# Will this change to a Trainium2 kernel pass its check?

The kernel runs 3 model parts in a row (mamba780, stable3, mt5d) on the 8 cores of one Trainium2 chip. It is written with Tile and Bass and kept as a source tree under src/, which a build step joins into one file. The check builds it, runs it in the instruction-level simulator with the race detector on, and compares the outputs with a reference. The source before the change passes.

## The change

~~~diff
--- a/src/main.py
+++ b/src/main.py
@@ -23,9 +23,5 @@
         for loads in (mamba_plan.small_loads, stable_plan.small_loads):
             for name, pieces in loads(k):
                 k.stream.start(name, pieces, "scalar")
-        consts.make(k)
-        consts.make_late(k)
-        schedule.mamba(k)
-        schedule.stable(k)
-        schedule.mt5(k)
+        schedule.run(k)
 
--- a/src/mamba780/inproj.py
+++ b/src/mamba780/inproj.py
@@ -1,23 +1,28 @@
 from src.common import pe
 from src.common.base import F32, FN, P
-from src.mamba780.config import CC, HEADS, KC, PIECE, T, UC
+from src.mamba780.config import CC, HEADS, KC, PIECE, PIECES, T, UC
 def steps(k):
     ps = k.bank(6, (P, HEADS), F32, "m_ps_dt")
     pe.chain(k, ps[:], [(k["m_ht"][:, c, :], k["m_wdt"][:, c, :]) for c in range(KC)])
     return ps
-def project(k, ps, name, chunks):
-    for c in range(KC):
-        for m in range(chunks):
-            opens = c == 0 and m % 4 == 0
-            weight = k[f"{name}{c // PIECE}"][:, c % PIECE, m * P : (m + 1) * P]
-            k.nc.tensor.matmul(ps[:, m, :], weight, k["m_ht"][:, c, :], start=opens, stop=c == KC - 1, skip_group_check=True)
+class Projection:
+    def __init__(self, k, name, bank, chunks):
+        self.k, self.name, self.chunks = k, name, chunks
+        self.ps = k.bank(bank, (P, chunks, T), F32, "ps_" + name)
+    def add(self, n):
+        k, weight = self.k, self.k[f"{self.name}{n}"]
+        for c in range(PIECE):
+            for m in range(self.chunks):
+                opens = n == 0 and c == 0 and m % 4 == 0
+                closes = n == PIECES - 1 and c == PIECE - 1
+                k.nc.tensor.matmul(self.ps[:, m, :], weight[:, c, m * P : (m + 1) * P], k["m_ht"][:, n * PIECE + c, :], start=opens, stop=closes, skip_group_check=True)
 def channels(k):
-    ps = k.bank(0, (P, UC, T), F32, "m_ps_u")
-    project(k, ps, "m_wu", UC)
-    k.nc.scalar.copy(k["m_ut"][:, :2, 3 : 3 + T], ps[:, :2, :])
-    k.nc.vector.tensor_copy(k["m_ut"][:, 2:, 3 : 3 + T], ps[:, 2:, :])
+    return Projection(k, "m_wu", 0, UC)
 def gate(k):
-    ps = k.bank(2, (P, CC, T), F32, "m_ps_z")
-    project(k, ps, "m_wz", CC)
-    k.nc.scalar.activation(out=k["m_gate"][:], in_=ps[:], func=FN.Silu)
+    return Projection(k, "m_wz", 2, CC)
+def keep_channels(k, u):
+    k.nc.scalar.copy(k["m_ut"][:, 4:, 3 : 3 + T], u.ps[:, 4:, :])
+    k.nc.vector.tensor_copy(k["m_ut"][:, :4, 3 : 3 + T], u.ps[:, :4, :])
+def keep_gate(k, z):
+    k.nc.scalar.activation(out=k["m_gate"][:], in_=z.ps[:], func=FN.Silu)
 
--- a/src/mamba780/norm.py
+++ b/src/mamba780/norm.py
@@ -1,25 +1,27 @@
 from src.common import pe
-from src.common.base import ALU, BF16, F32, FN, P, spread
+from src.common.base import ALU, BF16, F32, P, spread
 from src.common.norms import rms_scale
-from src.mamba780.config import CC, CH, D, EPS, HEADS, KC, T, TAPS, UC
-def vectors(k):
-    nc = k.nc
+from src.mamba780.config import CC, EPS, HEADS, KC, T, TAPS, UC
+def spread_vectors(k):
     ps = k.bank(3, (P, 3 * HEADS), F32, "m_ps_vec")
     pe.chain(k, ps[:], [(k["ones"][:1, :], k["m_small"][:])])
-    nc.vector.tensor_copy(k["m_vec"][:], ps[:])
+    k.nc.vector.tensor_copy(k["m_vec"][:], ps[:])
+def diagonals(k):
+    nc = k.nc
     for half in range(2):
         rows = slice(64 * half, 64 * half + 64)
-        nc.vector.tensor_copy(k["m_scol"][rows, :], k["m_vec"][rows, 2 * HEADS + half :: 2])
-    col = k.bank(7, (P, 2, 512), BF16, "m_ps_col")
+        nc.gpsimd.tensor_copy(k["m_scol"][rows, :], k["m_vec"][rows, 2 * HEADS + half :: 2])
+    col = k.bank(7, (P, UC, TAPS), BF16, "m_ps_tap")
     for m in range(UC):
-        pe.flip(k, col[:, 0, TAPS * m : TAPS * m + TAPS], k["m_taps"][:, m * P : (m + 1) * P])
-    pe.flip(k, col[:, 1, :CC], k["m_go"][:])
-    nc.vector.tensor_copy(k["m_tcol"][:], col[:, 0, : UC * TAPS].rearrange("p (m j) -> p m j", j=TAPS))
-    nc.vector.tensor_copy(k["m_gcol"][:], col[:, 1, :CC])
+        pe.flip(k, col[:, m, :], k["m_taps"][:, m * P : (m + 1) * P])
+    nc.vector.tensor_copy(k["m_tcol"][:], col[:])
     for m in range(UC):
         nc.gpsimd.tensor_tensor(out=k["m_diag"][:, m], in0=spread(k["ident"][:], 1, TAPS), in1=spread(k["m_tcol"][:, m], 2, P), op=ALU.mult)
     nc.gpsimd.tensor_tensor(out=k["m_sdiag"][:], in0=spread(k["ident"][:], 1, CC), in1=spread(k["m_scol"][:], 2, P), op=ALU.mult)
-    nc.gpsimd.memset(k["m_ut"][:, :, :3], 0.0)
+def gain_columns(k):
+    col = k.bank(7, (P, CC), BF16, "m_ps_go")
+    pe.flip(k, col[:], k["m_go"][:])
+    k.nc.vector.tensor_copy(k["m_gcol"][:], col[:])
 def norm(k):
     nc = k.nc
     rms_scale(k, k["m_scale"][:], k["m_x"][:], k["m_junk"][:], EPS)
--- a/src/mamba780/outproj.py
+++ b/src/mamba780/outproj.py
@@ -33,7 +33,7 @@
         nc.vector.bn_stats(out=stat[:, 6 * n : 6 * n + 6], in_=out[:, a:b])
 def hand_over(k, every):
     exchange.gather(k, every[:].bitcast(F32), k["m_out"][FIRST:].bitcast(F32))
-    pe.warm(k, 4, k["m_mg"][:].rearrange("p c t -> p (c t)"), WARM)
+    pe.warm(k, 4, k["m_out"][:, :OUT], 2 * WARM)
 def store(k, every):
     first, out = k["m_first"], k.outs[0].rearrange("p (r n) -> p r n", r=8)
     k.nc.gpsimd.dma_start(out=out[FIRST:], in_=every[:, :, :OUT])
--- a/src/mamba780/plan.py
+++ b/src/mamba780/plan.py
@@ -6,21 +6,21 @@
     ("m_xs", (P, OUT), BF16, "boot", "mamba_out"),
     ("m_small", (1, 3 * HEADS), BF16, "boot", "mamba_in"),
     ("m_ga", (P, KC), BF16, "boot", "mamba_norm"),
-    ("m_go", (CC, P), BF16, "boot", "mamba_in"),
-    ("m_taps", (TAPS, UC * P), BF16, "boot", "mamba_in"),
+    ("m_go", (CC, P), BF16, "boot", "mamba_mix"),
+    ("m_taps", (TAPS, UC * P), BF16, "boot", "mamba_decay"),
     ("m_wdt", (P, KC, HEADS), BF16, "boot", "mamba_in"),
-    *((f"m_wu{n}", (P, PIECE, UC * P), BF16, "boot", "mamba_in") for n in range(PIECES)),
-    *((f"m_wz{n}", (P, PIECE, CH), BF16, "boot", "mamba_in") for n in range(PIECES)),
+    *((f"m_wu{n}", (P, PIECE, UC * P), BF16, "boot", "mamba_decay") for n in range(PIECES)),
+    *((f"m_wz{n}", (P, PIECE, CH), BF16, "boot", "mamba_mix") for n in range(PIECES)),
     ("m_wo", (P, CC, D), BF16, "boot", "mamba_out"),
     ("m_junk", (P, D), BF16, "mamba_norm", "mamba_norm"),
     ("m_xn", (P, D), BF16, "mamba_norm", "mamba_norm"),
     ("m_scale", (P, 1), F32, "mamba_norm", "mamba_norm"),
-    ("m_ht", (P, KC, T), BF16, "mamba_norm", "mamba_in"),
+    ("m_ht", (P, KC, T), BF16, "mamba_norm", "mamba_mix"),
     ("m_vec", (P, 3 * HEADS), F32, "mamba_norm", "mamba_decay"),
     ("m_gcol", (P, CC), F32, "mamba_norm", "mamba_mix"),
-    ("m_tcol", (P, UC, TAPS), BF16, "mamba_norm", "mamba_in"),
+    ("m_tcol", (P, UC, TAPS), BF16, "mamba_norm", "mamba_decay"),
     ("m_diag", (P, UC, TAPS, P), BF16, "mamba_norm", "mamba_conv"),
-    ("m_scol", (P, CC), F32, "mamba_norm", "mamba_in"),
+    ("m_scol", (P, CC), F32, "mamba_norm", "mamba_decay"),
     ("m_sdiag", (P, CC, P), BF16, "mamba_norm", "mamba_mix"),
     ("m_ut", (P, UC, T + 4), BF16, "boot", "mamba_conv"),
     ("m_gate", (P, CC, T), F32, "mamba_in", "mamba_mix"),
@@ -52,10 +52,11 @@
     yield "m_ga", one(i["mamba780_g_a"][:].rearrange("(p c) -> p c", p=P))
     yield "m_wdt", one(i["mamba780_w_dt"][:, :].rearrange("(p c) n -> p c n", p=P))
     yield "m_wz0", one(wz[:, parts[0], :])
+    taps = i["mamba780_taps"]
     for n, part in enumerate(parts):
         yield f"m_wu{n}", [(at[:, :, :CH], wu[:, part, ds(pid * CH, CH)]), (at[:, :, CH:], wu[:, part, 8 * CH :])]
-    taps = i["mamba780_taps"]
-    yield "m_taps", [(at[:, :CH], taps[:, ds(pid * CH, CH)]), (at[:, CH:], taps[:, 8 * CH :])]
+        if n == 0:
+            yield "m_taps", [(at[:, :CH], taps[:, ds(pid * CH, CH)]), (at[:, CH:], taps[:, 8 * CH :])]
     for n, part in enumerate(parts[1:]):
         yield f"m_wz{n + 1}", one(wz[:, part, :])
     yield "m_go", one(i["mamba780_g_o"][:].rearrange("(c p) -> c p", p=P))
--- a/src/schedule.py
+++ b/src/schedule.py
@@ -1,5 +1,5 @@
-from src.common import pe
-from src.common.base import F32, P
+from src.common import consts, pe
+from src.common.base import ENGINE, F32, P
 from src.mamba780 import conv, decay, inproj
 from src.mamba780 import mix as mamba_mix
 from src.mamba780 import norm as mamba_norm
@@ -15,23 +15,32 @@
     "mt5_self", "mt5_cross", "mt5_ffn", "end",
 ]
 def mamba(k):
-    pe.warm(k, 7, k["ones"][:], 36)
+    pe.warm(k, 7, k["ones"][:], 20)
     swap = mamba_out.open_exchange(k)
     k.enter("mamba_norm")
     mamba_norm.norm(k)
     k.enter("mamba_in")
-    dt = inproj.steps(k)
-    mamba_norm.vectors(k)
+    mamba_norm.spread_vectors(k)
+    steps = inproj.steps(k)
+    u, z = inproj.channels(k), inproj.gate(k)
+    z.add(0)
     k.enter("mamba_decay")
-    decay.step_sizes(k, dt)
+    decay.step_sizes(k, steps)
+    u.add(0)
+    mamba_norm.diagonals(k)
     decay.fades(k)
-    inproj.channels(k)
-    inproj.gate(k)
+    u.add(1)
+    u.add(2)
+    inproj.keep_channels(k, u)
     k.enter("mamba_conv")
+    z.add(1)
     conv.conv(k)
     k.enter("mamba_mix")
     mamba_mix.links(k)
     mamba_mix.values(k)
+    z.add(2)
+    inproj.keep_gate(k, z)
+    mamba_norm.gain_columns(k)
     mamba_mix.mix(k)
     k.enter("mamba_out")
     mamba_out.shares(k, swap)
@@ -47,17 +56,28 @@
     k.enter("stable_pairs")
     qkv.query(k)
     values.clear_pad(k)
+    k.enter("stable_t0")
     mix = k.bank(7, (P, HEADS * B), F32, "s_ps_mix")
-    for t in range(TILES):
-        k.enter(f"stable_t{t}")
+    first = [scores.products(k, 0, a) for a in range(2)]
+    scores.sums(k, 0, 0, first[0])
+    qkv.key_and_value(k)
+    scores.sums(k, 0, 1, first[1])
+    scores.softmax(k, 0)
+    for t in range(1, TILES + 1):
+        if t < TILES:
+            k.enter(f"stable_t{t}")
+            first = [scores.products(k, t, 0)]
+        values.weights(k, t - 1)
+        if t < TILES:
+            first.append(scores.products(k, t, 1))
+            for a in range(2):
+                scores.sums(k, t, a, first[a])
+        values.turn(k, t - 1)
+        if t < TILES:
+            scores.softmax(k, t)
+        values.mix(k, t - 1, mix)
         if t == 1:
             mamba_out.store(k, k["s_y0"])
-        s = scores.scores(k, t)
-        if t == 0:
-            qkv.key_and_value(k)
-        scores.softmax(k, t, s)
-        values.weights(k, t)
-        values.mix(k, t, mix)
     values.finish(k, mix)
     k.enter("stable_out")
     stable_out.send(k)
@@ -73,4 +93,11 @@
     cross.run(k)
     k.enter("mt5_ffn")
     ffn.run(k)
+def run(k):
+    with k.tc.manual_schedule(engines={ENGINE.PE, ENGINE.Activation, ENGINE.DVE, ENGINE.Pool}):
+        consts.make(k)
+        consts.make_late(k)
+        mamba(k)
+        stable(k)
+        mt5(k)
 
--- a/src/stable3/norm.py
+++ b/src/stable3/norm.py
@@ -42,7 +42,7 @@
             else:
                 nc.vector.tensor_scalar(out=out, in0=in_, scalar1=gain, scalar2=bias, op0=ALU.mult, op1=ALU.add)
 def plain_row(k):
-    nc, x = k.nc, k["s_x2"]
-    nc.gpsimd.tensor_copy(x[:, :WIDE].rearrange("p (r n) -> p r n", n=OUT), k["s_y0"][:, :, :OUT])
-    nc.gpsimd.tensor_copy(x[:, WIDE:], x[:, : D - WIDE])
+    act, x = k.nc.scalar, k["s_x2"]
+    act.copy(x[:, :WIDE].rearrange("p (r n) -> p r n", n=OUT), k["s_y0"][:, :, :OUT])
+    act.copy(x[:, WIDE:], x[:, : D - WIDE])
 
--- a/src/stable3/plan.py
+++ b/src/stable3/plan.py
@@ -7,9 +7,9 @@
     ("s_g", (2 * KC, P), BF16, "boot", "stable_norm"),
     ("s_turn", (1, 2 * TURN), BF16, "boot", "stable_norm"),
     ("s_wq", (P, KC, CH), BF16, "boot", "stable_pairs"),
-    ("s_wk", (P, KC, CH), BF16, "mamba_hand", "stable_t0"),
+    ("s_wk", (P, KC, CH), BF16, "stable_norm", "stable_t0"),
     ("s_wv", (P, KC, CH), BF16, "stable_norm", "stable_t0"),
-    *((f"s_k{t}{a}", (P, HALF, E), BF16, "stable_norm", f"stable_t{t}") for t in range(TILES) for a in range(2)),
+    *((f"s_k{t}{a}", (P, HALF, E), BF16, ("boot", "mamba_hand")[a] if t == 0 else "stable_norm", f"stable_t{t}") for t in range(TILES) for a in range(2)),
     *((f"s_v{t}{a}", (P, FILLED), BF16, "stable_norm" if t < 2 else "stable_t1", f"stable_t{t}") for t in range(TILES) for a in range(2)),
     ("s_wo", (E, 32, CH), BF16, "stable_t1", "stable_out"),
     ("s_gb", (P, 2, KC), F32, "mamba_norm", "stable_norm"),
@@ -37,13 +37,15 @@
 ]
 def loads(k):
     i = k.ins
-    for n in "qkv":
-        yield f"s_w{n}", [(at[:], i[f"stable3_w_{n}"][:, :].rearrange("(c p) n -> p c n", p=P))]
     past = i["stable3_k_past"].rearrange("b h s e -> (b h) s e").rearrange("(t p) s e -> t p s e", p=P)
     keys = [(f"s_k{t}{a}", [(at[:], past[t, :, a * HALF : (a + 1) * HALF, :])]) for t in range(TILES) for a in range(2)]
+    new = [(f"s_w{n}", [(at[:], i[f"stable3_w_{n}"][:, :].rearrange("(c p) n -> p c n", p=P))]) for n in "qkv"]
     past = i["stable3_v_past"].rearrange("b h (p i) e -> (b h p) (i e)", i=GROUP).rearrange("(o p) n -> p o n", p=P)
     values = [(f"s_v{n // 2}{n % 2}", [(at[:], past[:, n * BLOCK : (n + 1) * BLOCK, :])]) for n in range(2 * TILES)]
-    yield from keys[:4]
+    yield new[0]
+    yield from keys[:2]
+    yield from new[1:]
+    yield from keys[2:4]
     yield from values[:2]
     yield from keys[4:]
     yield from values[2:]
--- a/src/stable3/scores.py
+++ b/src/stable3/scores.py
@@ -1,24 +1,22 @@
 from src.common import pe
 from src.common.base import ALU, AX, F32, FN, P, spread
 from src.stable3.config import E, HALF, RUN, SCALE
-def scores(k, t):
-    nc = k.nc
-    q = spread(k["s_q"][:, t, :], 1, HALF)
-    for a in range(2):
-        prod = k[f"s_prod{a}"]
-        nc.vector.tensor_tensor(out=prod[:], in0=k[f"s_k{t}{a}"][:], in1=q, op=ALU.mult)
-        ps = k.bank(2 * a, (P, 2, 512), F32, "s_ps_s")
-        part = HALF // 2
-        for g in range(2):
-            rows = prod[:, g * part : (g + 1) * part]
-            out = ps[:, g, : part * RUN].rearrange("p (s e) -> p s e", e=RUN)
-            pe.chain(k, out, [(k["ident"][:], rows[:, :, e : e + RUN]) for e in range(0, E, RUN)])
-        sums = k["s_s"][:, t, a * HALF : (a + 1) * HALF].rearrange("p (g s) -> p g s", g=2)
-        nc.vector.tensor_reduce(out=sums, in_=ps[:, :, : part * RUN].rearrange("p g (s e) -> p g s e", e=RUN), axis=AX.X, op=ALU.add)
-    return k["s_s"][:, t, :]
-def softmax(k, t, s):
+def products(k, t, a):
+    prod, part = k[f"s_prod{a}"], HALF // 2
+    k.nc.vector.tensor_tensor(out=prod[:], in0=k[f"s_k{t}{a}"][:], in1=spread(k["s_q"][:, t, :], 1, HALF), op=ALU.mult)
+    ps = k.bank(2 * a, (P, 2, 512), F32, "s_ps_s")
+    for g in range(2):
+        rows = prod[:, g * part : (g + 1) * part]
+        out = ps[:, g, : part * RUN].rearrange("p (s e) -> p s e", e=RUN)
+        pe.chain(k, out, [(k["ident"][:], rows[:, :, e : e + RUN]) for e in range(0, E, RUN)])
+    return ps
+def sums(k, t, a, ps):
+    part = HALF // 2
+    out = k["s_s"][:, t, a * HALF : (a + 1) * HALF].rearrange("p (g s) -> p g s", g=2)
+    k.nc.vector.tensor_reduce(out=out, in_=ps[:, :, : part * RUN].rearrange("p g (s e) -> p g s e", e=RUN), axis=AX.X, op=ALU.add)
+def softmax(k, t):
     nc, soft = k.nc, k["s_soft"][:, t]
-    new = k["s_new"][:, t : t + 1]
+    s, new = k["s_s"][:, t, :], k["s_new"][:, t : t + 1]
     top, shift, total, fresh = (soft[:, n : n + 1] for n in range(4))
     nc.vector.tensor_reduce(out=top, in_=s, axis=AX.X, op=ALU.max)
     nc.vector.tensor_scalar(out=shift, in0=top, scalar1=new, scalar2=-SCALE, op0=ALU.max, op1=ALU.mult)
--- a/src/stable3/values.py
+++ b/src/stable3/values.py
@@ -3,18 +3,17 @@
 from src.stable3.config import BLOCK, E, FILLED, GROUP, HEADS, S
 def weights(k, t):
     nc, soft = k.nc, k["s_soft"][:, t]
-    inverse = soft[:, 4:5]
-    pm = k[f"s_pm{t % 2}"]
-    p = k["s_p"][:, t, :].rearrange("m (p i) -> m i p", i=GROUP)
+    inverse, p = soft[:, 4:5], k["s_p"][:, t, :]
+    nc.vector.tensor_scalar(out=p, in0=p, scalar1=inverse, scalar2=None, op0=ALU.mult)
+    out = k[f"s_pm{t % 2}"][:].rearrange("m i (g p) -> m i g p", g=GROUP)
     mask = spread(spread(k["octet"][:], 1, GROUP), 3, S // GROUP)
-    out = pm[:].rearrange("m i (g p) -> m i g p", g=GROUP)
-    nc.vector.tensor_scalar(out=k["s_p"][:, t, :], in0=k["s_p"][:, t, :], scalar1=inverse, scalar2=None, op0=ALU.mult)
-    nc.vector.tensor_tensor(out=out, in0=spread(p, 2, GROUP), in1=mask, op=ALU.mult)
+    nc.vector.tensor_tensor(out=out, in0=spread(p.rearrange("m (p i) -> m i p", i=GROUP), 2, GROUP), in1=mask, op=ALU.mult)
+    nc.vector.tensor_scalar(out=k["s_vs"][:, t, :E], in0=k["s_vn"][:, t, :], scalar1=soft[:, 3:4], scalar2=inverse, op0=ALU.mult, op1=ALU.mult)
+def turn(k, t):
     ps = k.bank(4 + t % 2, (P, GROUP, P), BF16, "s_ps_pt")
     for i in range(GROUP):
-        pe.flip(k, ps[:, i, :], pm[:, i, :])
-    nc.scalar.copy(k[f"s_pt{t % 2}"][:], ps[:])
-    nc.vector.tensor_scalar(out=k["s_vs"][:, t, :E], in0=k["s_vn"][:, t, :], scalar1=soft[:, 3:4], scalar2=inverse, op0=ALU.mult, op1=ALU.mult)
+        pe.flip(k, ps[:, i, :], k[f"s_pm{t % 2}"][:, i, :])
+    k.nc.scalar.copy(k[f"s_pt{t % 2}"][:], ps[:])
 def mix(k, t, ps):
     pe.chain(k, ps[:, t * P : (t + 1) * P], [(k["s_vs"][:, t, :], k["ident"][:])], first=t == 0, last=False)
     pt = k[f"s_pt{t % 2}"]
~~~

## Review

No result has been printed yet. The change wraps the compute in manual_schedule and moves tile lifetimes in the two plans. What does src/main.py set up around the replaced lines: which pools, streams and scheduling modes surround the calls to consts, mamba, stable and mt5?

~~~text
$ cat -n src/main.py | sed -n '1,60p'
1	from contextlib import ExitStack
2	from src import schedule
3	from src.common import consts
4	from src.common.arena import Arena
5	from src.common.kernel import Kernel
6	from src.common.stream import Stream
7	from src.mamba780 import config as mamba_config
8	from src.mamba780 import plan as mamba_plan
9	from src.mt5d import config as mt5_config
10	from src.mt5d import plan as mt5_plan
11	from src.stable3 import config as stable_config
12	from src.stable3 import plan as stable_plan
13	def input_shard_spec():
14	    return {**mamba_config.SHARDS, **stable_config.SHARDS, **mt5_config.SHARDS}
15	def tile_stack_mamba780_stable3_mt5d_kernel(tc, ins, outs):
16	    with ExitStack() as stack:
17	        rows = consts.ROWS + mamba_plan.ROWS + stable_plan.ROWS + mt5_plan.ROWS
18	        arena = Arena(tc, schedule.STAGES, rows)
19	        arena.open(stack)
20	        k = Kernel(tc, ins, outs, arena)
21	        k.stream = Stream(k, [mamba_plan.loads(k), stable_plan.loads(k), mt5_plan.loads(k)])
22	        k.enter("boot")
23	        for loads in (mamba_plan.small_loads, stable_plan.small_loads):
24	            for name, pieces in loads(k):
25	                k.stream.start(name, pieces, "scalar")
26	        consts.make(k)
27	        consts.make_late(k)
28	        schedule.mamba(k)
29	        schedule.stable(k)
30	        schedule.mt5(k)
~~~

src/main.py lines 15 to 30 showed an Arena fed with STAGES and rows, a Kernel, and a Stream of the three loads generators, with no manual schedule around the calls. How does src/common/arena.py place the rows, and what reuses bytes when a stage ends?

~~~text
$ cat -n src/common/arena.py | sed -n '1,80p'
1	from src.common.base import P, WORD
2	SBUF_BYTES = 212_800
3	ALIGN = 64
4	BANK = 2048
5	BANKS = 8
6	def width(shape, dtype):
7	    n = WORD[dtype]
8	    for s in shape[1:]:
9	        n *= s
10	    return n
11	class Arena:
12	    def __init__(self, tc, stages, rows):
13	        self.tc, self.order = tc, {s: i for i, s in enumerate(stages)}
14	        self.rows = {r[0]: r for r in rows}
15	        assert len(self.rows) == len(rows), "a tile name is used twice"
16	        self.offset = self._place(rows)
17	        self.tiles, self.counts = {}, {}
18	    def _life(self, row):
19	        a, b = self.order[row[3]], self.order[row[4]]
20	        assert a <= b, row
21	        return a, b
22	    def _place(self, rows):
23	        offset, placed = {}, []
24	        for row in sorted(rows, key=lambda r: (-width(r[1], r[2]), self._life(r)[0])):
25	            size = -(-width(row[1], row[2]) // ALIGN) * ALIGN
26	            a, b = self._life(row)
27	            taken = sorted((o, o + s) for o, s, c, d in placed if a <= d and c <= b)
28	            at = 0
29	            for lo, hi in taken:
30	                if at + size <= lo:
31	                    break
32	                at = max(at, hi)
33	            assert at + size <= SBUF_BYTES, f"no room for {row[0]}: {at + size} bytes"
34	            offset[row[0]] = at
35	            placed.append((at, size, a, b))
36	        self.used = max(o + s for o, s, _, _ in placed)
37	        return offset
38	    def open(self, stack):
39	        self.sbuf = stack.enter_context(self.tc.sbuf_pool(name="arena", bufs=1))
40	        self.psum = stack.enter_context(self.tc.psum_pool(name="banks", bufs=1))
41	    def __getitem__(self, name):
42	        if name not in self.tiles:
43	            _, shape, dtype, _, _ = self.rows[name]
44	            self.tiles[name] = self.sbuf.tile(list(shape), dtype, name=name, offset=self.offset[name])
45	        return self.tiles[name]
46	    def bank(self, first, shape, dtype, name):
47	        n = self.counts[name] = self.counts.get(name, 0) + 1
48	        assert first * BANK + width(shape, dtype) <= BANKS * BANK and shape[0] <= P
49	        return self.psum.tile(list(shape), dtype, name=f"{name}_{n}", offset=first * BANK)
~~~

src/common/arena.py lines 22 to 49 showed first-fit offsets by width and stage life, asserted against SBUF_BYTES, with PSUM banks placed at explicit offsets on every bank() request. How does src/common/stream.py issue the weight loads, on which queues, and when relative to stages?

~~~text
$ cat -n src/common/stream.py | sed -n '1,60p'
1	from src.common.order import follow
2	PIECE = 1280
3	RING = 14
4	LOADED = 16
5	class Stream:
6	    def __init__(self, k, lists):
7	        self.k, self.waiting = k, [load for loads in lists for load in loads]
8	        self.ring = [k.tc.alloc_semaphore(f"load_{n}") for n in range(RING)]
9	        self.turn, self.held = 0, None
10	    def hold(self, arrived):
11	        self.held = arrived
12	    def start(self, name, pieces, queue="sync"):
13	        k, sem = self.k, self.ring[self.turn % RING]
14	        self.turn += 1
15	        tile = k[name]
16	        piece = PIECE if name.startswith("s_") else None
17	        with k.tc.tile_critical(name=f"load_{name}", done={(sem, LOADED * len(pieces)): [tile[:]]}) as section:
18	            for index, source in pieces:
19	                getattr(k.nc, queue).dma_start(out=tile[index], in_=source, max_dma_last_dim=piece).then_inc(sem, LOADED)
20	        if self.held is not None:
21	            follow(k, section, self.held.ins, "bulk load after a gather")
22	    def reach(self, stage):
23	        order, rows = self.k.arena.order, self.k.arena.rows
24	        now = [load for load in self.waiting if order[rows[load[0]][3]] <= order[stage]]
25	        self.waiting = [load for load in self.waiting if order[rows[load[0]][3]] > order[stage]]
26	        for load in now:
27	            self.start(*load)
~~~

src/common/stream.py lines 3 to 26 showed fourteen ring semaphores, one taken per load in turn, with each load's tile declared done at a count of LOADED per piece. The ring reuse depends on how the library counts a critical section's done semaphores. manual_schedule is also likely described on a page of docs. Which docs lines mention manual_schedule, tile_critical or done?

~~~text
$ grep -rnE 'manual_schedule|tile_critical|done=' docs
(library or docs, not printed)
~~~

The docs grep pointed to docs/trainium-docs/programming-models/02-tile.md lines 86, 118 to 184. What do lines 135 to 212 say of shared done semaphores, entry counts and manual_schedule refusals?

~~~text
$ cat -n docs/trainium-docs/programming-models/02-tile.md | sed -n '135,212p'
(library or docs, not printed)
~~~

02-tile.md line 157 says of sections with done= that an increment of a listed semaphore is held until the section before has its full count, which answers the doubt on the ring of load semaphores; lines 184 to 206 keep the written order on each engine listed for the region, and line 206 names a compile stop for an instruction whose pool slot is freed by nothing but a later one on its own engine. Which PSUM banks does each phase take, so which could be retaken while score banks stay open?

~~~text
$ grep -rnE '\.bank\(|bank=|pe\.warm|def warm' src
src/stable3/norm.py:8:    g = k.bank(6, (P, 2 * KC), BF16, "s_ps_g")
src/stable3/norm.py:11:    ps = k.bank(6, (P, 2 * TURN), F32, "s_ps_turn")
src/stable3/norm.py:34:        ps = k.bank(bank, (P, b - a, B), BF16, "s_ps_ht")
src/stable3/values.py:13:    ps = k.bank(4 + t % 2, (P, GROUP, P), BF16, "s_ps_pt")
src/stable3/outproj.py:8:    ps = k.bank(0, (B, CH), F32, "s_ps_out")
src/stable3/scores.py:10:        ps = k.bank(2 * a, (P, 2, 512), F32, "s_ps_s")
src/stable3/qkv.py:5:    ps = k.bank(n + 1, (B, CH), F32, "s_ps_qkv")
src/stable3/qkv.py:9:    ps = k.bank(4, (P, TILES, 512), F32, "s_ps_pair")
src/mamba780/mix.py:5:    ps = k.bank(7, (P, T), F32, "m_ps_link")
src/mamba780/mix.py:9:    ps = k.bank(3, (P, CC, P), BF16, "m_ps_val")
src/mamba780/mix.py:17:    ps = k.bank(6, (P, CC, T), F32, "m_ps_mix")
src/mamba780/mix.py:26:    ss = k.bank(7, (P, 1), F32, "m_ps_ss")
src/mamba780/norm.py:7:    ps = k.bank(3, (P, 3 * HEADS), F32, "m_ps_vec")
src/mamba780/norm.py:13:    col = k.bank(7, (P, 2, 512), BF16, "m_ps_col")
src/mamba780/norm.py:29:        ps = k.bank(4 + half, (P, KC // 2, T), BF16, "m_ps_ht")
src/mamba780/inproj.py:5:    ps = k.bank(6, (P, HEADS), F32, "m_ps_dt")
src/mamba780/inproj.py:15:    ps = k.bank(0, (P, UC, T), F32, "m_ps_u")
src/mamba780/inproj.py:20:    ps = k.bank(2, (P, CC, T), F32, "m_ps_z")
src/mamba780/decay.py:17:    run = k.bank(6, (P, HEADS), F32, "m_ps_run")
src/mamba780/decay.py:20:    ps = k.bank(4, (P, HEADS, T), F32, "m_ps_fade")
src/mamba780/conv.py:5:    ps = k.bank(0, (P, UC, T), F32, "m_ps_conv")
src/mamba780/outproj.py:15:        ps = k.bank(n, (T, PAIR), F32, "m_ps_share")
src/mamba780/outproj.py:22:    pe.warm(k, 4, k["m_mg"][:].rearrange("p c t -> p (c t)"), WARM)
src/mamba780/outproj.py:27:    ps = k.bank(0, (T, OUT), F32, "m_ps_out")
src/mamba780/outproj.py:36:    pe.warm(k, 4, k["m_mg"][:].rearrange("p c t -> p (c t)"), WARM)
src/schedule.py:18:    pe.warm(k, 7, k["ones"][:], 36)
src/schedule.py:50:    mix = k.bank(7, (P, HEADS * B), F32, "s_ps_mix")
src/common/pe.py:6:def warm(k, bank, view, n):
src/common/pe.py:7:    ps = k.bank(bank, (P, view.shape[-1]), F32, "warm")
src/common/kernel.py:10:        return self.arena.bank(*args)
src/mt5d/selfattn.py:14:    v = k.bank(2, (T, CH), F32, "t_ps_v")
src/mt5d/selfattn.py:17:    s = k.bank(3, (T, HEADS, T), F32, "t_ps_s")
src/mt5d/selfattn.py:21:    pt = k.bank(4, (T, HEADS, T), BF16, "t_ps_pt")
src/mt5d/selfattn.py:22:    mix = k.bank(5, (P, 2, T), F32, "t_ps_mix")
src/mt5d/norm.py:10:    ps = k.bank(7, (P, KC, T), BF16, "t_ps_ht")
src/mt5d/cross.py:11:    mix = k.bank(5, (P, 2, T), F32, "t_ps_cmix")
src/mt5d/cross.py:13:        s = k.bank(2 * (h % 2), (T, 2, 512), F32, "t_ps_cs")
src/mt5d/cross.py:18:        pt = k.bank(4, (P, MC, T), BF16, "t_ps_cpt")
src/mt5d/memory.py:8:        ps = k.bank(2, (P, KC, P), BF16, "t_ps_mem")
src/mt5d/memory.py:17:            ps = k.bank(6, (E, M // 2), F32, "t_ps_ck")
(45 lines in all)
~~~

The change drops the memset of m_ut columns 0 to 2 that stands in the old vectors function. Where else in src/ are m_ut, m_gcol, m_scol and s_y0 read or written?

~~~text
$ grep -rnE 'm_ut|m_gcol|m_scol|m_gate"|m_out"|s_y0|s_x2|m_first|SLOT|FIRST' src
src/stable3/norm.py:20:    sent = k["s_y0"][:].bitcast(F32)[:, :, OUT // 2 :].rearrange("p r (n s) -> p r n s", n=2)
src/stable3/norm.py:27:    nc, y0 = k.nc, k["s_y0"][:, :, :OUT]
src/stable3/norm.py:45:    nc, x = k.nc, k["s_x2"]
src/stable3/norm.py:46:    nc.gpsimd.tensor_copy(x[:, :WIDE].rearrange("p (r n) -> p r n", n=OUT), k["s_y0"][:, :, :OUT])
src/stable3/config.py:3:FIRST = 32
src/stable3/plan.py:2:from src.mamba780.config import SLOT
src/stable3/plan.py:5:    ("s_y0", (B, 8, SLOT), BF16, "mamba_hand", "stable_t1"),
src/stable3/plan.py:6:    ("s_x2", (B, D), BF16, "stable_norm", "stable_out"),
src/stable3/outproj.py:10:    k.nc.vector.tensor_tensor(out=k["s_out"][:], in0=ps[:], in1=k["s_x2"][:, ds(k.pid("vector") * CH, CH)], op=ALU.add)
src/mamba780/mix.py:23:    nc.vector.tensor_tensor(out=k["m_y"][:], in0=ps[:], in1=k["m_gate"][:], op=ALU.mult)
src/mamba780/mix.py:24:    nc.vector.tensor_tensor(out=k["m_mg"][:], in0=k["m_y"][:], in1=spread(k["m_gcol"][:], 2, T), op=ALU.mult)
src/mamba780/norm.py:12:        nc.vector.tensor_copy(k["m_scol"][rows, :], k["m_vec"][rows, 2 * HEADS + half :: 2])
src/mamba780/norm.py:18:    nc.vector.tensor_copy(k["m_gcol"][:], col[:, 1, :CC])
src/mamba780/norm.py:21:    nc.gpsimd.tensor_tensor(out=k["m_sdiag"][:], in0=spread(k["ident"][:], 1, CC), in1=spread(k["m_scol"][:], 2, P), op=ALU.mult)
src/mamba780/norm.py:22:    nc.gpsimd.memset(k["m_ut"][:, :, :3], 0.0)
src/mamba780/config.py:14:SLOT = OUT + 24
src/mamba780/inproj.py:17:    k.nc.scalar.copy(k["m_ut"][:, :2, 3 : 3 + T], ps[:, :2, :])
src/mamba780/inproj.py:18:    k.nc.vector.tensor_copy(k["m_ut"][:, 2:, 3 : 3 + T], ps[:, 2:, :])
src/mamba780/inproj.py:22:    k.nc.scalar.activation(out=k["m_gate"][:], in_=ps[:], func=FN.Silu)
src/mamba780/plan.py:2:from src.mamba780.config import CC, CH, D, HEADS, KC, OUT, PACK, PIECE, PIECES, SLOT, T, TAPS, UC
src/mamba780/plan.py:3:from src.stable3.config import FIRST
src/mamba780/plan.py:20:    ("m_gcol", (P, CC), F32, "mamba_norm", "mamba_mix"),
src/mamba780/plan.py:23:    ("m_scol", (P, CC), F32, "mamba_norm", "mamba_in"),
src/mamba780/plan.py:25:    ("m_ut", (P, UC, T + 4), BF16, "boot", "mamba_conv"),
src/mamba780/plan.py:26:    ("m_gate", (P, CC, T), F32, "mamba_in", "mamba_mix"),
src/mamba780/plan.py:41:    ("m_out", (P, SLOT), BF16, "mamba_out", "stable_t1"),
src/mamba780/plan.py:42:    ("m_first", (FIRST, 8, OUT), BF16, "stable_t1", "stable_t1"),
src/mamba780/conv.py:7:        pe.chain(k, ps[:, m, :], [(k["m_diag"][:, m, j, :], k["m_ut"][:, m, j : j + T]) for j in range(TAPS)])
src/mamba780/outproj.py:6:from src.stable3.config import FIRST
src/mamba780/outproj.py:29:    out = k["m_out"]
src/mamba780/outproj.py:35:    exchange.gather(k, every[:].bitcast(F32), k["m_out"][FIRST:].bitcast(F32))
src/mamba780/outproj.py:38:    first, out = k["m_first"], k.outs[0].rearrange("p (r n) -> p r n", r=8)
src/mamba780/outproj.py:39:    k.nc.gpsimd.dma_start(out=out[FIRST:], in_=every[:, :, :OUT])
src/mamba780/outproj.py:40:    exchange.gather(k, first[:], k["m_out"][:FIRST, :OUT])
src/mamba780/outproj.py:41:    k.nc.gpsimd.dma_start(out=out[:FIRST], in_=first[:])
src/schedule.py:40:    mamba_out.hand_over(k, k["s_y0"])
src/schedule.py:54:            mamba_out.store(k, k["s_y0"])
~~~

Whether a bank or a byte range is freed at its last use or at the next allocation decides the deadlock risk. What do lines 25 to 60 of 02-tile.md say of release times for tiles placed with offset?

~~~text
$ cat -n docs/trainium-docs/programming-models/02-tile.md | sed -n '22,60p'
(library or docs, not printed)
~~~

02-tile.md line 48 says of a tile placed with offset= that its first write is held until earlier-written tiles on its bytes are used for the last time. The bank grep gave score banks 0 and 2 (2*a) and qkv bank n + 1, and the m_ut grep showed the memset at src/mamba780/norm.py line 22 as that tile's literal pad writer. Which banks and engines does key_and_value use between products and the second sums?

~~~text
$ cat -n src/stable3/qkv.py | sed -n '1,50p'
1	from src.common import pe
2	from src.common.base import ALU, AX, F32, P, spread
3	from src.stable3.config import B, CH, E, HEADS, KC, TILES, TURN
4	def project(k, n):
5	    ps = k.bank(n + 1, (B, CH), F32, "s_ps_qkv")
6	    pe.chain(k, ps[:], [(k["s_ht"][:, c, :], k["s_w" + "qkv"[n]][:, c, :]) for c in range(KC)])
7	    k.nc.scalar.copy(k["s_qkv"][:, n, :], ps[:])
8	def pairs(k, first, count):
9	    ps = k.bank(4, (P, TILES, 512), F32, "s_ps_pair")
10	    row = ps[:, :, : count * E].rearrange("p t (n e) -> p t n e", e=E)
11	    for t in range(TILES):
12	        pe.chain(k, row[:, t], [(k["pick"][:, t, h, :], k["s_qkv"][:, first : first + count, h * E : (h + 1) * E]) for h in range(HEADS)])
13	    return row
14	def rotate(k, row, out):
15	    nc, rot, cs = k.nc, k["s_rot"], k["s_cs"]
16	    lo, hi, turn = slice(0, TURN), slice(TURN, 2 * TURN), slice(0, 2 * TURN)
17	    def table(n, part):
18	        return spread(cs[:, n, part], 1, TILES)
19	    nc.scalar.copy(out[:, :, 2 * TURN :], row[:, :, 2 * TURN :])
20	    nc.vector.tensor_tensor(out=rot[:, 0], in0=row[:, :, turn], in1=table(0, turn), op=ALU.mult)
21	    nc.vector.tensor_tensor(out=rot[:, 1, :, lo], in0=row[:, :, hi], in1=table(1, lo), op=ALU.mult)
22	    nc.vector.tensor_tensor(out=rot[:, 1, :, hi], in0=row[:, :, lo], in1=table(1, hi), op=ALU.mult)
23	    nc.vector.tensor_tensor(out=out[:, :, turn], in0=rot[:, 0], in1=rot[:, 1], op=ALU.add)
24	def query(k):
25	    project(k, 0)
26	    rotate(k, pairs(k, 0, 1)[:, :, 0], k["s_q"])
27	def key_and_value(k):
28	    nc = k.nc
29	    project(k, 1)
30	    project(k, 2)
31	    row = pairs(k, 1, 2)
32	    rotate(k, row[:, :, 0], k["s_kn"])
33	    nc.scalar.copy(k["s_vn"][:], row[:, :, 1])
34	    nc.vector.tensor_tensor(out=k["s_kn"][:], in0=k["s_kn"][:], in1=k["s_q"][:], op=ALU.mult)
35	    nc.vector.tensor_reduce(out=k["s_new"][:], in_=k["s_kn"][:], axis=AX.X, op=ALU.add)
~~~

For m_ut, src/mamba780/conv.py line 7 reads from column j on, while src/mamba780/inproj.py lines 17 and 18 write from column 3. Is there another memset in src/, through a name built from parts, that fills columns 0 to 2?

~~~text
$ grep -rnE 'memset|iota|k\[name\]|k\[n\]|k\[f' src
src/stable3/values.py:7:    pm = k[f"s_pm{t % 2}"]
src/stable3/values.py:16:    nc.scalar.copy(k[f"s_pt{t % 2}"][:], ps[:])
src/stable3/values.py:20:    pt = k[f"s_pt{t % 2}"]
src/stable3/values.py:22:        v, first, at = k[f"s_v{t}{o // BLOCK}"], o * GROUP, o % BLOCK * GROUP * E
src/stable3/values.py:28:    k.nc.gpsimd.memset(k["s_vs"][:, :, E:], 0.0)
src/stable3/scores.py:8:        prod = k[f"s_prod{a}"]
src/stable3/scores.py:9:        nc.vector.tensor_tensor(out=prod[:], in0=k[f"s_k{t}{a}"][:], in1=q, op=ALU.mult)
src/mamba780/norm.py:22:    nc.gpsimd.memset(k["m_ut"][:, :, :3], 0.0)
src/mamba780/inproj.py:12:            weight = k[f"{name}{c // PIECE}"][:, c % PIECE, m * P : (m + 1) * P]
src/common/stream.py:15:        tile = k[name]
src/common/consts.py:14:    k.nc.gpsimd.memset(out, keep)
src/common/consts.py:18:    k.nc.gpsimd.memset(k["ones"][:], 1.0)
src/common/consts.py:20:        k.nc.gpsimd.memset(k["eps"][:, n : n + 1], value)
src/mt5d/norm.py:7:    scale, xn, ht = (k[f"t_{name}_{stage}"] for name in ("scale", "xn", "ht"))
src/mt5d/norm.py:8:    rms_scale(k, scale[:], x, k[f"t_junk_{stage}"][:], EPS)
src/mt5d/memory.py:6:    k.nc.gpsimd.memset(k["t_mix"][:], 0.0)
~~~

The greps showed no other memset of m_ut, and src/stable3/qkv.py lines 5 to 35 showed key_and_value taking banks 2 and 3 and rotating the new key on DVE, which the diff places before the second sums. For the score banks, pe.chain decides which engine first writes banks 2 and 3 in src/stable3/qkv.py. What do lines 1 to 40 of src/common/pe.py emit, and on which engine?

~~~text
$ cat -n src/common/pe.py | sed -n '1,40p'
1	from src.common.base import F32, P
2	def chain(k, out, pairs, first=True, last=True):
3	    pairs = list(pairs)
4	    for i, (lhs, rhs) in enumerate(pairs):
5	        k.nc.tensor.matmul(out, lhs, rhs, start=first and i == 0, stop=last and i == len(pairs) - 1, skip_group_check=True)
6	def warm(k, bank, view, n):
7	    ps = k.bank(bank, (P, view.shape[-1]), F32, "warm")
8	    for _ in range(n):
9	        k.nc.tensor.matmul(ps[:], k["ident"][:], view, start=True, stop=True, skip_group_check=True)
10	def flip(k, out, in_):
11	    n = in_.shape[0]
12	    k.nc.tensor.transpose(out, in_, k["ident"][:n, :n])
~~~

src/common/pe.py puts the chains on PE. The bank cycle turns on the engine of the second sums, which the change writes as a vector tensor_reduce in sums. Does the old src/stable3/scores.py put the same reduce on the vector engine, with the bank at 2*a spanning two banks?

~~~text
$ cat -n src/stable3/scores.py | sed -n '1,35p'
1	from src.common import pe
2	from src.common.base import ALU, AX, F32, FN, P, spread
3	from src.stable3.config import E, HALF, RUN, SCALE
4	def scores(k, t):
5	    nc = k.nc
6	    q = spread(k["s_q"][:, t, :], 1, HALF)
7	    for a in range(2):
8	        prod = k[f"s_prod{a}"]
9	        nc.vector.tensor_tensor(out=prod[:], in0=k[f"s_k{t}{a}"][:], in1=q, op=ALU.mult)
10	        ps = k.bank(2 * a, (P, 2, 512), F32, "s_ps_s")
11	        part = HALF // 2
12	        for g in range(2):
13	            rows = prod[:, g * part : (g + 1) * part]
14	            out = ps[:, g, : part * RUN].rearrange("p (s e) -> p s e", e=RUN)
15	            pe.chain(k, out, [(k["ident"][:], rows[:, :, e : e + RUN]) for e in range(0, E, RUN)])
16	        sums = k["s_s"][:, t, a * HALF : (a + 1) * HALF].rearrange("p (g s) -> p g s", g=2)
17	        nc.vector.tensor_reduce(out=sums, in_=ps[:, :, : part * RUN].rearrange("p g (s e) -> p g s e", e=RUN), axis=AX.X, op=ALU.add)
18	    return k["s_s"][:, t, :]
19	def softmax(k, t, s):
20	    nc, soft = k.nc, k["s_soft"][:, t]
21	    new = k["s_new"][:, t : t + 1]
22	    top, shift, total, fresh = (soft[:, n : n + 1] for n in range(4))
23	    nc.vector.tensor_reduce(out=top, in_=s, axis=AX.X, op=ALU.max)
24	    nc.vector.tensor_scalar(out=shift, in0=top, scalar1=new, scalar2=-SCALE, op0=ALU.max, op1=ALU.mult)
25	    nc.scalar.activation(out=k["s_p"][:, t, :], in_=s, func=FN.Exp, scale=SCALE, bias=shift, accum_out=total)
26	    nc.scalar.activation(out=fresh, in_=new, func=FN.Exp, scale=SCALE, bias=shift)
27	    nc.vector.tensor_tensor(out=total, in0=total, in1=fresh, op=ALU.add)
28	    nc.vector.reciprocal(out=soft[:, 4:5], in_=total)
~~~

src/stable3/scores.py lines 10 and 17 put the score sums on the vector engine over two banks from 2*a. The question now is whether the build refuses the bank cycle at stable_t0, ahead of any simulated read of the unwritten m_ut columns.

## Verdict

1. The change fixes written order on PE, Activation, DVE and Pool. At stable_t0 it writes products 0 and 1, sums(0, 0), key_and_value, sums(0, 1). Before, each half was summed before the next, and key_and_value came after both.
2. Bank cycle, fires: products(0, 1) fills bank 2*1 with (P, 2, 512) F32, 4096 bytes, banks 2 and 3. project(1) and project(2) (src/stable3/qkv.py line 5) take banks 2 and 3. Tile makes their first PE write wait for the last use of the score tile, the DVE reduce in sums(0, 1). On DVE, rotate's multiplications (lines 20 to 22) stand ahead of it; they need pairs, hence s_qkv, copied from those banks. PE waits for DVE, and DVE for PE.
3. Second fault, m_ut: the memset of columns 0 to 2 (src/mamba780/norm.py line 22) is dropped; a grep over src/ showed no other literal writer, and conv.py line 7 reads them. Likely a bad read, but in the simulator, after the build.
4. Load ring: closed, since with done= an increment of a listed semaphore waits for the previous section's count.
5. s_v tiles read after the next stage's loads: those loads wait for the last use; mix does not need them.
6. Arena fit and the written Pool order of the exchanges stay open, weighed as lower.

Forecast: deadlock.

## The check

~~~text
tile_stack_mamba780_stable3_mt5d.py: 34 modules, 1066 lines
E   concourse.bass_interp.DeadlockException: Deadlock detected!
E   Tile t_mem_916 (needed by I-2198, InstRemoteWaitInc from src/common/stream.py:17) is waiting for a slot of tag 'offset=99840 bytes=7680 bufs=1 align_bytes=32' of pool 'arena' (bufs=1); live tiles on the bytes of that tag's free slots: s_v00_705.
E   Tile t_wck_921 (needed by I-2203, InstRemoteWaitInc from src/common/stream.py:17) is waiting for a slot of tag 'offset=113664 bytes=2304 bufs=1 align_bytes=32' of pool 'arena' (bufs=1); live tiles on the bytes of that tag's free slots: s_v01_710.
E   Tile t_wcv_926 (needed by I-2208, InstRemoteWaitInc from src/common/stream.py:17) is waiting for a slot of tag 'offset=115968 bytes=2304 bufs=1 align_bytes=32' of pool 'arena' (bufs=1); live tiles on the bytes of that tag's free slots: s_v01_710.
E   Tile t_wq_1133 (needed by I-2218, InstRemoteWaitInc from src/common/stream.py:17) is waiting for a slot of tag 'offset=118272 bytes=2304 bufs=1 align_bytes=32' of pool 'arena' (bufs=1); live tiles on the bytes of that tag's free slots: s_v01_710, s_v10_725.
E   Tile t_wk_1138 (needed by I-2223, InstRemoteWaitInc from src/common/stream.py:17) is waiting for a slot of tag 'offset=120576 bytes=2304 bufs=1 align_bytes=32' of pool 'arena' (bufs=1); live tiles on the bytes of that tag's free slots: s_v10_725.
E   Tile t_wv_1143 (needed by I-2228, InstRemoteWaitInc from src/common/stream.py:17) is waiting for a slot of tag 'offset=122880 bytes=2304 bufs=1 align_bytes=32' of pool 'arena' (bufs=1); live tiles on the bytes of that tag's free slots: s_v10_725.
E   Tile t_wcq_1154 (needed by I-2238, InstRemoteWaitInc from src/common/stream.py:17) is waiting for a slot of tag 'offset=125184 bytes=2304 bufs=1 align_bytes=32' of pool 'arena' (bufs=1); live tiles on the bytes of that tag's free slots: s_v10_725.
E   Tile t_wco_1491 (needed by I-2243, InstRemoteWaitInc from src/common/stream.py:17) is waiting for a slot of tag 'offset=57344 bytes=12288 bufs=1 align_bytes=32' of pool 'arena' (bufs=1); live tiles on the bytes of that tag's free slots: s_k10_695, s_k11_700.
E   Tile s_v21_906 (needed by I-2188, InstRemoteWaitInc from src/common/stream.py:17) is waiting for a slot of tag 'offset=10240 bytes=10240 bufs=1 align_bytes=32' of pool 'arena' (bufs=1); live tiles on the bytes of that tag's free slots: s_wk_685.
E   Tile s_wo_911 (needed by I-2193, InstRemoteWaitInc from src/common/stream.py:17) is waiting for a slot of tag 'offset=24576 bytes=20480 bufs=1 align_bytes=32' of pool 'arena' (bufs=1); live tiles on the bytes of that tag's free slots: s_wk_685, s_wv_690.
E   Tile t_wg_1497 (needed by I-2248, InstRemoteWaitInc from src/common/stream.py:17) is waiting for a slot of tag 'offset=86272 bytes=3072 bufs=1 align_bytes=32' of pool 'arena' (bufs=1); live tiles on the bytes of that tag's free slots: s_k20_715.
E   Tile t_wu_1502 (needed by I-2253, InstRemoteWaitInc from src/common/stream.py:17) is waiting for a slot of tag 'offset=89344 bytes=3072 bufs=1 align_bytes=32' of pool 'arena' (bufs=1); live tiles on the bytes of that tag's free slots: s_k20_715, s_k21_720.
E   Tile t_g_931 (needed by I-2213, InstRemoteWaitInc from src/common/stream.py:17) is waiting for a slot of tag 'offset=166400 bytes=64 bufs=1 align_bytes=32' of pool 'arena' (bufs=1); live tiles on the bytes of that tag's free slots: s_ht_657.
E   Tile m_first_1126 (needed by I-1128, InstRemoteDMABroadcastHostgenTriggerAnt from src/common/exchange.py:8) is waiting for a slot of tag 'offset=20480 bytes=3072 bufs=1 align_bytes=32' of pool 'arena' (bufs=1); live tiles on the bytes of that tag's free slots: s_wk_685.
E   Tile s_ps_qkv_2_824 (needed by I-825, InstMatmult from src/common/pe.py:5) is waiting for a slot of tag 'offset=4096 bytes=2048 bufs=1 align_bytes=32' of pool 'banks' (bufs=1); live tiles on the bytes of that tag's free slots: s_ps_s_2_805.
E   If tiles on the same bytes must be live at the same time, give one of them other bytes, for example with offset= or a larger ring window.
Core 0 deadlocked waiting for tile slot t_mem_916 (space=SB, bytes=983040, tag=Some("offset=99840 bytes=7680 bufs=1 align_bytes=32_arena_95")) in I-2198
Core 0 deadlocked waiting for tile slot t_wck_921 (space=SB, bytes=294912, tag=Some("offset=113664 bytes=2304 bufs=1 align_bytes=32_arena_95")) in I-2203
Core 0 deadlocked waiting for tile slot t_wcv_926 (space=SB, bytes=294912, tag=Some("offset=115968 bytes=2304 bufs=1 align_bytes=32_arena_95")) in I-2208
Core 0 deadlocked waiting for tile slot t_wq_1133 (space=SB, bytes=294912, tag=Some("offset=118272 bytes=2304 bufs=1 align_bytes=32_arena_95")) in I-2218
Core 0 deadlocked waiting for tile slot t_wk_1138 (space=SB, bytes=294912, tag=Some("offset=120576 bytes=2304 bufs=1 align_bytes=32_arena_95")) in I-2223
Core 0 deadlocked waiting for tile slot t_wv_1143 (space=SB, bytes=294912, tag=Some("offset=122880 bytes=2304 bufs=1 align_bytes=32_arena_95")) in I-2228
Core 0 deadlocked waiting for tile slot t_wcq_1154 (space=SB, bytes=294912, tag=Some("offset=125184 bytes=2304 bufs=1 align_bytes=32_arena_95")) in I-2238
Core 0 deadlocked waiting for tile slot t_wco_1491 (space=SB, bytes=1572864, tag=Some("offset=57344 bytes=12288 bufs=1 align_bytes=32_arena_95")) in I-2243
Core 0 deadlocked waiting for tile slot s_v21_906 (space=SB, bytes=1310720, tag=Some("offset=10240 bytes=10240 bufs=1 align_bytes=32_arena_95")) in I-2188
Core 0 deadlocked waiting for tile slot s_wo_911 (space=SB, bytes=2621440, tag=Some("offset=24576 bytes=20480 bufs=1 align_bytes=32_arena_95")) in I-2193
Core 0 deadlocked waiting for tile slot t_wg_1497 (space=SB, bytes=393216, tag=Some("offset=86272 bytes=3072 bufs=1 align_bytes=32_arena_95")) in I-2248
Core 0 deadlocked waiting for tile slot t_wu_1502 (space=SB, bytes=393216, tag=Some("offset=89344 bytes=3072 bufs=1 align_bytes=32_arena_95")) in I-2253
Core 0 deadlocked waiting for tile slot t_g_931 (space=SB, bytes=8192, tag=Some("offset=166400 bytes=64 bufs=1 align_bytes=32_arena_95")) in I-2213
Core 0 deadlocked waiting for tile slot m_first_1126 (space=SB, bytes=393216, tag=Some("offset=20480 bytes=3072 bufs=1 align_bytes=32_arena_95")) in I-1128
Core 0 deadlocked waiting for tile slot s_ps_qkv_2_824 (space=PSUM, bytes=262144, tag=Some("offset=4096 bytes=2048 bufs=1 align_bytes=32_banks_98")) in I-825
(cores stuck: [0]; every core's waits and its program are in check.log)
1 failed
~~~

## Finding the cause

The output names s_ps_qkv_2 waiting for live s_ps_s_2 at offset 4096 in banks, the predicted cycle. The other listed slots name SBUF tiles such as s_wk and s_v00. Does the changed tree still hold no writer of the first m_ut columns, which the build stop would hide?

~~~text
$ grep -rnE 'm_ut|memset|m_all' src
src/stable3/values.py:27:    k.nc.gpsimd.memset(k["s_vs"][:, :, E:], 0.0)
src/mamba780/inproj.py:24:    k.nc.scalar.copy(k["m_ut"][:, 4:, 3 : 3 + T], u.ps[:, 4:, :])
src/mamba780/inproj.py:25:    k.nc.vector.tensor_copy(k["m_ut"][:, :4, 3 : 3 + T], u.ps[:, :4, :])
src/mamba780/plan.py:25:    ("m_ut", (P, UC, T + 4), BF16, "boot", "mamba_conv"),
src/mamba780/plan.py:39:    ("m_all", (P, 8, PACK), BF16, "boot", "mamba_out"),
src/mamba780/conv.py:7:        pe.chain(k, ps[:, m, :], [(k["m_diag"][:, m, j, :], k["m_ut"][:, m, j : j + T]) for j in range(TAPS)])
src/mamba780/outproj.py:10:    return exchange.Exchange(k, k["m_all"][:].bitcast(F32), exchange.SWAP)
src/mamba780/outproj.py:24:    nc, every, total = k.nc, k["m_all"], k["m_rms"][:]
src/common/consts.py:14:    k.nc.gpsimd.memset(out, keep)
src/common/consts.py:18:    k.nc.gpsimd.memset(k["ones"][:], 1.0)
src/common/consts.py:20:        k.nc.gpsimd.memset(k["eps"][:, n : n + 1], value)
src/mt5d/memory.py:6:    k.nc.gpsimd.memset(k["t_mix"][:], 0.0)
~~~

Other banks for the two later projections, on which no tile is still open, would break the bank cycle. src/stable3/norm.py line 34 takes s_ps_ht at a variable bank. Which banks do lines 1 to 46 use ahead of the query projection, so that a moved bank meets no tile that is still open?

~~~text
$ cat -n src/stable3/norm.py | sed -n '1,48p'
1	from src.common import pe
2	from src.common.base import ALU, BF16, F32, FN, P
3	from src.common.norms import inverse_root
4	from src.mamba780.config import OUT
5	from src.stable3.config import B, D, EPS, KC, TURN, WC, WIDE
6	def vectors(k):
7	    nc = k.nc
8	    g = k.bank(6, (P, 2 * KC), BF16, "s_ps_g")
9	    pe.flip(k, g[:], k["s_g"][:])
10	    nc.vector.tensor_copy(k["s_gb"][:].rearrange("p a c -> p (a c)"), g[:])
11	    ps = k.bank(6, (P, 2 * TURN), F32, "s_ps_turn")
12	    pe.chain(k, ps[:], [(k["ones"][:1, :], k["s_turn"][:])])
13	    cs = k["s_cs"]
14	    for half in range(2):
15	        out = slice(half * TURN, (half + 1) * TURN)
16	        nc.vector.tensor_copy(cs[:, 0, out], ps[:, :TURN])
17	        nc.vector.tensor_scalar(out=cs[:, 1, out], in0=ps[:, TURN:], scalar1=2.0 * half - 1.0, scalar2=None, op0=ALU.mult)
18	def statistics(k):
19	    nc, stat, mean = k.nc, k["s_stat"], k["s_mean"]
20	    sent = k["s_y0"][:].bitcast(F32)[:, :, OUT // 2 :].rearrange("p r (n s) -> p r n s", n=2)
21	    parts = stat[:, :16].rearrange("p (r n) s -> p r n s", n=2)
22	    k.stream.hold(nc.vector.tensor_copy(parts, sent))
23	    nc.vector.tensor_copy(stat[:, 16:], stat[:, :11])
24	    nc.vector.bn_aggr(out=mean[:, :2], in_=stat[:])
25	    inverse_root(k, mean[:, 2:3], mean[:, 1:2], 1.0, EPS)
26	def norm(k):
27	    nc, y0 = k.nc, k["s_y0"][:, :, :OUT]
28	    statistics(k)
29	    mean = k["s_mean"]
30	    xn = k["s_xn"][:].rearrange("p (r n) -> p r n", n=OUT)
31	    for a, b in ((0, 4), (4, 8)):
32	        nc.vector.tensor_scalar(out=xn[:, a:b], in0=y0[:, a:b], scalar1=mean[:, :1], scalar2=mean[:, 2:3], op0=ALU.subtract, op1=ALU.mult)
33	    for bank, a, b in ((3, 0, 6), (4, 6, 12)):
34	        ps = k.bank(bank, (P, b - a, B), BF16, "s_ps_ht")
35	        for c in range(a, b):
36	            pe.flip(k, ps[:, c - a, :], k["s_xn"][:, c * P : (c + 1) * P])
37	        for c in [*range(a, b), *range(WC + a, min(WC + b, KC))]:
38	            gain, bias = k["s_gb"][:, 0, c : c + 1], k["s_gb"][:, 1, c : c + 1]
39	            out, in_ = k["s_ht"][:, c, :], ps[:, c % WC - a, :]
40	            if bank == 4:
41	                nc.scalar.activation(out=out, in_=in_, func=FN.Identity, scale=gain, bias=bias)
42	            else:
43	                nc.vector.tensor_scalar(out=out, in0=in_, scalar1=gain, scalar2=bias, op0=ALU.mult, op1=ALU.add)
44	def plain_row(k):
45	    act, x = k.nc.scalar, k["s_x2"]
46	    act.copy(x[:, :WIDE].rearrange("p (r n) -> p r n", n=OUT), k["s_y0"][:, :, :OUT])
47	    act.copy(x[:, WIDE:], x[:, : D - WIDE])
~~~

The changed schedule sets the order of PE and DVE at stable_t0. Which lines of the changed src/schedule.py put key_and_value between the two sums?

~~~text
$ cat -n src/schedule.py | sed -n '50,103p'
50	def stable(k):
51	    stable_norm.vectors(k)
52	    stable_norm.norm(k)
53	    k.enter("stable_norm")
54	    stable_norm.plain_row(k)
55	    k.enter("stable_qkv")
56	    k.enter("stable_pairs")
57	    qkv.query(k)
58	    values.clear_pad(k)
59	    k.enter("stable_t0")
60	    mix = k.bank(7, (P, HEADS * B), F32, "s_ps_mix")
61	    first = [scores.products(k, 0, a) for a in range(2)]
62	    scores.sums(k, 0, 0, first[0])
63	    qkv.key_and_value(k)
64	    scores.sums(k, 0, 1, first[1])
65	    scores.softmax(k, 0)
66	    for t in range(1, TILES + 1):
67	        if t < TILES:
68	            k.enter(f"stable_t{t}")
69	            first = [scores.products(k, t, 0)]
70	        values.weights(k, t - 1)
71	        if t < TILES:
72	            first.append(scores.products(k, t, 1))
73	            for a in range(2):
74	                scores.sums(k, t, a, first[a])
75	        values.turn(k, t - 1)
76	        if t < TILES:
77	            scores.softmax(k, t)
78	        values.mix(k, t - 1, mix)
79	        if t == 1:
80	            mamba_out.store(k, k["s_y0"])
81	    values.finish(k, mix)
82	    k.enter("stable_out")
83	    stable_out.send(k)
84	    memory.transpose(k)
85	    stable_out.project(k)
86	    stable_out.hand_over(k)
87	    memory.keys(k)
88	    stable_out.store(k)
89	def mt5(k):
90	    k.enter("mt5_self")
91	    selfattn.run(k, memory.values)
92	    k.enter("mt5_cross")
93	    cross.run(k)
94	    k.enter("mt5_ffn")
95	    ffn.run(k)
96	def run(k):
97	    with k.tc.manual_schedule(engines={ENGINE.PE, ENGINE.Activation, ENGINE.DVE, ENGINE.Pool}):
98	        consts.make(k)
99	        consts.make_late(k)
100	        mamba(k)
101	        stable(k)
102	        mt5(k)
~~~

The old src/stable3/values.py used bank 4 + t % 2 for the turned weights. Which banks and tiles do mix and turn use in the changed file?

~~~text
$ cat -n src/stable3/values.py | sed -n '1,36p'
1	from src.common import pe
2	from src.common.base import ALU, BF16, F32, P, spread
3	from src.stable3.config import BLOCK, E, FILLED, GROUP, HEADS, S
4	def weights(k, t):
5	    nc, soft = k.nc, k["s_soft"][:, t]
6	    inverse, p = soft[:, 4:5], k["s_p"][:, t, :]
7	    nc.vector.tensor_scalar(out=p, in0=p, scalar1=inverse, scalar2=None, op0=ALU.mult)
8	    out = k[f"s_pm{t % 2}"][:].rearrange("m i (g p) -> m i g p", g=GROUP)
9	    mask = spread(spread(k["octet"][:], 1, GROUP), 3, S // GROUP)
10	    nc.vector.tensor_tensor(out=out, in0=spread(p.rearrange("m (p i) -> m i p", i=GROUP), 2, GROUP), in1=mask, op=ALU.mult)
11	    nc.vector.tensor_scalar(out=k["s_vs"][:, t, :E], in0=k["s_vn"][:, t, :], scalar1=soft[:, 3:4], scalar2=inverse, op0=ALU.mult, op1=ALU.mult)
12	def turn(k, t):
13	    ps = k.bank(4 + t % 2, (P, GROUP, P), BF16, "s_ps_pt")
14	    for i in range(GROUP):
15	        pe.flip(k, ps[:, i, :], k[f"s_pm{t % 2}"][:, i, :])
16	    k.nc.scalar.copy(k[f"s_pt{t % 2}"][:], ps[:])
17	def mix(k, t, ps):
18	    pe.chain(k, ps[:, t * P : (t + 1) * P], [(k["s_vs"][:, t, :], k["ident"][:])], first=t == 0, last=False)
19	    pt = k[f"s_pt{t % 2}"]
20	    for o in range(2 * BLOCK):
21	        v, first, at = k[f"s_v{t}{o // BLOCK}"], o * GROUP, o % BLOCK * GROUP * E
22	        for i in range(GROUP):
23	            a = at + i * E
24	            w = min(P, FILLED - a)
25	            pe.chain(k, ps[:w, t * P + first : t * P + first + GROUP], [(v[:, a : a + w], pt[:, i, first : first + GROUP])], first=False)
26	def clear_pad(k):
27	    k.nc.gpsimd.memset(k["s_vs"][:, :, E:], 0.0)
28	def finish(k, ps):
29	    k.nc.vector.tensor_copy(k["s_mix"][:], ps[:E].rearrange("e (b h) -> e h b", h=HEADS))
~~~

The changed tree showed key_and_value at src/schedule.py line 63 between the two sums, the earlier s_ps_ht banks 3 and 4 read for s_ht, and no literal writer of the m_ut pad columns. Do banks 4 and 5 for the later projections, with the pad memset restored, let the kernel build and match the reference?

The message names s_ps_qkv_2 at offset 4096, bank 2, waiting for live s_ps_s_2. In src/schedule.py line 61 opens both score tiles, the second on banks 2 and 3; line 63 writes key_and_value before line 64, sums(0, 1), the last use of that tile. project(1) on PE waits for this DVE reduce, while DVE stands at rotate, which waits through pairs and s_qkv for project(1). The listed s_wk, s_wv, s_ht, s_v and s_k waits likely follow from it. The change brought in the order of lines 61 to 64 and put PE and DVE in manual_schedule; no run so far separates the two. Banks 4 and 5 become free once q is rotated, which the products need too. Apart from the message, the change also dropped the memset of m_ut columns 0 to 2, which conv.py line 7 reads; the patch restores it.

~~~diff
--- a/src/mamba780/norm.py
+++ b/src/mamba780/norm.py
@@ -8,6 +8,7 @@
     k.nc.vector.tensor_copy(k["m_vec"][:], ps[:])
 def diagonals(k):
     nc = k.nc
+    nc.gpsimd.memset(k["m_ut"][:, :, :3], 0.0)
     for half in range(2):
         rows = slice(64 * half, 64 * half + 64)
         nc.gpsimd.tensor_copy(k["m_scol"][rows, :], k["m_vec"][rows, 2 * HEADS + half :: 2])
--- a/src/stable3/qkv.py
+++ b/src/stable3/qkv.py
@@ -2,7 +2,7 @@
 from src.common.base import ALU, AX, F32, P, spread
 from src.stable3.config import B, CH, E, HEADS, KC, TILES, TURN
 def project(k, n):
-    ps = k.bank(n + 1, (B, CH), F32, "s_ps_qkv")
+    ps = k.bank(n + 3, (B, CH), F32, "s_ps_qkv")
     pe.chain(k, ps[:], [(k["s_ht"][:, c, :], k["s_w" + "qkv"[n]][:, c, :]) for c in range(KC)])
     k.nc.scalar.copy(k["s_qkv"][:, n, :], ps[:])
 def pairs(k, first, count):
~~~

The build should find no cycle: projections 1 and 2 take banks 4 and 5 after the query rotation and are copied out before pairs takes banks 4 to 6. The convolution should read written pad columns. The check likely passes; an unread Pool order of the exchanges is the remaining doubt.

~~~text
tile_stack_mamba780_stable3_mt5d.py: 34 modules, 1067 lines
Relative error of output 0 in the simulator: 4.145e-03
Relative error of output 1 in the simulator: 5.260e-03
Relative error of output 2 in the simulator: 8.105e-03
1 passed
~~~

The fix was run again with one part left out at a time (lines of the changed kernel):
- src/mamba780/norm.py:11: needed; without it: E   concourse.bass_interp.WorkerFailure: Worker process crashed during simulation: 1 (exit code 1), 2 (exit code 1), 3 (exit code 1), 4 (exit code 1), 5 (exit code 1), 6 (exit code 1), 7 (exit code 1)
- src/stable3/qkv.py:5: needed; without it: E   concourse.bass_interp.DeadlockException: Deadlock detected!

## Why

In the changed src/schedule.py, key_and_value stands between products(0, 1) and sums(0, 1). The tile s_ps_s_2 holds banks 2 and 3 until the vector reduce in sums(0, 1), while project(1) in src/stable3/qkv.py takes bank 2 for s_ps_qkv_2. The rotation ahead of that reduce on DVE needs project(1), so the waits close a cycle; the build's message names both tiles. With the bank change left out of the fix, a deadlock returned. No run isolates manual_schedule. The dropped m_ut memset is a second fault: without it workers crashed; that line names no read. In written order on PE and DVE, key_and_value between the two sums deadlocked with projections 1 and 2 on banks 2 and 3 and held on 4 and 5; the source before, without manual_schedule, held on 2 and 3 with key_and_value after both sums.

Read before the verdict: src/main.py:1-60, src/common/arena.py:1-80, src/common/stream.py:1-60, docs/trainium-docs/programming-models/02-tile.md:135-212, docs/trainium-docs/programming-models/02-tile.md:22-60, src/stable3/qkv.py:1-50, src/common/pe.py:1-40, src/stable3/scores.py:1-35.
